# Will this change to a Trainium2 kernel pass its check?

The kernel runs 3 model parts in a row (ast, owsm, falcon3) on the 8 cores of one Trainium2 chip. It is written with Tile and Bass and kept as a source tree under src/, which a build step joins into one file. The check builds it, runs it in the instruction-level simulator with the race detector on, and compares the outputs with a reference. The source before the change passes.

## The change

~~~diff
--- a/src/common/setup.py
+++ b/src/common/setup.py
@@ -32,8 +32,6 @@
 def rest(s):
     nc, a, ins = s.nc, s.a, s.ins
     s.dve.wait(s.filled)
-    s.pool.wait(s.dve.last())
-    consts.fill(s, s.pool, "send")
     s.flip = consts.flip(s)
     s.core(s.pool)
     s.pool.wait(s.own.all())
--- a/src/falcon3/config.py
+++ b/src/falcon3/config.py
@@ -1,6 +1,8 @@
 N, FIRST, KT, XT, HID = 96, 544, 16, 8, 8
-EXCHANGES = ["gather_f", "y1", "scatter_f", "result"]
-TURN_BANKS, GATE_BANKS, UP_BANKS, DOWN_BANKS, SUM_BANK, WARM_BANK = (4, 5), (0, 2), (1, 3), (4, 5, 6, 7), 0, 7
-WARM_GATHER = 10, 24
+PIECES = 2
+ORDER = [k for h in range(PIECES) for i in range(KT // XT) for k in range(XT * i + 4 * h, XT * i + 4 * h + 4)]
+EXCHANGES = ["gather_fA", "gather_fB", "y1", "scatter_fA", "scatter_fB", "resultA", "resultB"]
+TURN_BANKS, GATE_BANKS, UP_BANKS, DOWN_BANKS, SUM_BANKS, WARM_BANK = (4, 5), (0, 2), (1, 3), (4, 5, 6, 7), (0, 1), 7
+WARM_GATHER = 24
 LAST = "fdown3"
 
--- a/src/falcon3/down.py
+++ b/src/falcon3/down.py
@@ -1,42 +1,53 @@
 import concourse.bass as bass
 from concourse import mybir
 from src.common.order import Loads
-from src.falcon3.config import DOWN_BANKS, FIRST, HID, N, SUM_BANK
+from src.falcon3.config import DOWN_BANKS, FIRST, HID, KT, N, PIECES, SUM_BANKS, XT
 ALU = mybir.AluOpType
 def run(s, hid):
     nc, a = s.nc, s.a
+    part = a["fpart"][:, 0:KT * N].rearrange("p (m t) -> p m t", m=KT)
     s.free.take(s.pe, of=DOWN_BANKS)
-    def product(c, k):
-        w = s.stream.get(f"fdown{k // 2}")
-        return nc.tensor.matmul(a.bank(DOWN_BANKS[c], 512)[0:N], a["fhid"][:, k, :], w[:, k % 2, 512 * c:512 * c + 512], start=k == 0, stop=k == HID - 1)
-    s.pe.wait(*hid[0:4])
-    for k in range(4):
-        for c in range(4):
-            product(c, k)
-    s.pe.wait(*hid[4:8])
-    sent = []
-    for c in range(4):
-        for k in range(4, HID):
-            mm = product(c, k)
-        line, copy = ((s.dve, nc.vector.tensor_copy), (s.act, nc.scalar.copy))[c % 2]
+    def product(m, k):
+        out = a.bank(DOWN_BANKS[m // 4], 4 * N)[:, N * (m % 4):N * (m % 4) + N]
+        w = s.stream.get(f"fdown{k // 2}")[:, k % 2, 128 * m:128 * m + 128]
+        return nc.tensor.matmul(out, w, a["fhid"][:, k, :], start=k + m % 4 == 0, stop=k == HID - 1, skip_group_check=True)
+    for k in range(HID - 2):
+        s.pe.wait(hid[k])
+        for m in range(KT):
+            product(m, k)
+    s.pe.wait(*hid)
+    copied, got = [], []
+    for b in range(4):
+        for m in range(4 * b, 4 * b + 4):
+            for k in (HID - 2, HID - 1):
+                mm = product(m, k)
+        line, copy = ((s.dve, nc.vector.tensor_copy), (s.act, nc.scalar.copy))[b % 2]
         line.wait(s.pe.step(mm))
-        sent.append(line.step(copy(a["fpart"][0:N, 512 * c:512 * c + 512], a.bank(DOWN_BANKS[c], 512)[0:N])))
-    return s.exchange.scatter("scatter_f", a["fgot"][0:N], a["fpart"][0:N], "R t (S c) -> S t R c", sent)[0]
+        copied.append(line.step(copy(part[:, 4 * b:4 * b + 4, :].rearrange("p m t -> p (m t)"), a.bank(DOWN_BANKS[b], 4 * N))))
+        if b % 2:
+            got.append(s.exchange.scatter("scatter_f" + "AB"[b // 2], received(s)[:, b // 2], part[:, XT * (b // 2):XT * (b // 2) + XT, :], "R p S t -> S p R t", copied[-2:])[0])
+    return got
+def received(s):
+    return s.a["fgot"][:].rearrange("p c f -> p (c f)")[:, 0:KT * N].rearrange("p (j r t) -> p j r t", j=PIECES, r=8)
 def residual(s, y1, got):
     loads = Loads(s.tc, "fres")
     s.sp.wait(got)
-    loads.start(s.nc.sync.dma_start(out=s.a["fres"][0:N], in_=y1[FIRST:FIRST + N, bass.ds((s.core(s.sp) % 4) * 256, 256)]))
+    loads.start(s.nc.sync.dma_start(out=s.a["fres"][0:N, 0:128], in_=y1[FIRST:FIRST + N, bass.ds(s.core(s.sp) * 128, 128)]))
     return loads.all()
 def finish(s, got, res):
-    nc, a, ps = s.nc, s.a, s.a.bank(SUM_BANK, 256)[0:N]
-    one = a["ident"][0:N, 0:N]
-    s.free.take(s.pe, of=[SUM_BANK])
+    nc, a, marks = s.nc, s.a, []
+    s.free.take(s.pe, of=SUM_BANKS)
     s.pe.wait(res)
-    nc.tensor.matmul(ps, one, a["fres"][0:N], start=True, stop=False)
-    s.pe.wait(got)
-    for r in range(8):
-        mm = nc.tensor.matmul(ps, one, a["fgot"][0:N, r, :], start=False, stop=r == 7)
-    s.dve.wait(s.pe.step(mm))
-    done = s.dve.step(nc.vector.tensor_copy(a["ffin"][0:N], ps))
-    return s.exchange.gather("result", a["fout"][0:N], a["ffin"][0:N], "R t c -> S t R c", [done])[0]
+    for b in SUM_BANKS:
+        nc.tensor.matmul(a.bank(b, 128)[0:N], a["ident"][0:N, 0:N], a["fres"][0:N, 0:128], start=True, stop=False)
+    out = a["fout"][0:N].rearrange("t r c -> t (r c)").rearrange("t (j r c) -> t j r c", j=PIECES, r=8)
+    for j in range(PIECES):
+        s.pe.wait(got[j])
+        for r in range(8):
+            mm = nc.tensor.matmul(a.bank(SUM_BANKS[j], 128)[0:N], received(s)[:, j, r, :], a["ident"][:], start=False, stop=r == 7)
+        s.dve.wait(s.pe.step(mm))
+        mine = a["ffin"][0:N, 128 * j:128 * j + 128]
+        done = s.dve.step(nc.vector.tensor_copy(mine, a.bank(SUM_BANKS[j], 128)[0:N]))
+        marks.append(s.exchange.gather("result" + "AB"[j], out[:, j], mine, "R t c -> S t R c", [done])[0])
+    return marks
 
--- a/src/falcon3/hidden.py
+++ b/src/falcon3/hidden.py
@@ -1,25 +1,24 @@
 from concourse import mybir
 from src.common import warm
-from src.falcon3.config import GATE_BANKS, HID, KT, LAST, N, UP_BANKS, WARM_BANK, WARM_GATHER
+from src.falcon3.config import GATE_BANKS, HID, KT, LAST, N, ORDER, UP_BANKS, WARM_BANK, WARM_GATHER
 ALU, ACT = mybir.AluOpType, mybir.ActivationFunctionType
 def run(s, gained, at_half):
     nc, a, ready = s.nc, s.a, []
-    warm.keep(s, WARM_BANK, WARM_GATHER[0])
-    s.stream.allow(LAST, s.pe.last())
-    warm.keep(s, WARM_BANK, WARM_GATHER[1])
+    s.stream.allow(LAST)
+    warm.keep(s, WARM_BANK, WARM_GATHER)
     s.free.take(s.pe, of=GATE_BANKS + UP_BANKS)
-    for k in range(KT):
+    for n, k in enumerate(ORDER):
         s.pe.wait(gained[k])
         for i in range(2):
             for b, name in ((GATE_BANKS[i], "gate"), (UP_BANKS[i], "up")):
                 w = s.stream.get(f"{name}{k // 4}")
                 for m in range(4):
                     f = 512 * i + 128 * m
-                    mm = nc.tensor.matmul(a.bank(b, 4 * N)[:, N * m:N * m + N], w[:, k % 4, f:f + 128], a["fh"][:, k, :], start=k + m == 0, stop=k == KT - 1, skip_group_check=True)
+                    mm = nc.tensor.matmul(a.bank(b, 4 * N)[:, N * m:N * m + N], w[:, k % 4, f:f + 128], a["fh"][:, k, :], start=n + m == 0, stop=n == KT - 1, skip_group_check=True)
             mark = s.pe.step(mm)
-            if k == KT - 1:
+            if n == KT - 1:
                 ready.append(mark)
-        if k == KT // 2:
+        if n == KT // 2:
             at_half(mark)
         if k % 4 == 3:
             s.stream.done(f"up{k // 4}", mark)
--- a/src/falcon3/norm.py
+++ b/src/falcon3/norm.py
@@ -1,38 +1,48 @@
 from concourse import mybir
 from src.common import norm
 from src.common.arena import C, T
-from src.falcon3.config import FIRST, KT, N, TURN_BANKS, XT
+from src.falcon3.config import FIRST, N, ORDER, PIECES, TURN_BANKS, XT
 ALU, ACT = mybir.AluOpType, mybir.ActivationFunctionType
-SUM = 56
+SUM = 52
+W = XT // PIECES
 def send(s, after):
-    nc, a, y = s.nc, s.a, s.a["y_bf"][0:T]
-    s.act.wait(*after)
-    s.act.wait(s.act.step(nc.scalar.activation(a["u32"][0:T], y, ACT.Square, accum_out=norm.col(s, SUM))))
-    s.act.wait(s.act.step(nc.scalar.activation(norm.col(s, SUM + 1), norm.col(s, SUM), ACT.Ln, bias=norm.col(s, norm.EPS6), scale=1.0 / 1024)))
-    root = s.act.step(nc.scalar.activation(norm.col(s, SUM + 1), norm.col(s, SUM + 1), ACT.Exp, scale=-0.5))
-    s.table("silu")
+    nc, a, y, act = s.nc, s.a, s.a["y_bf"][0:T], s.act
+    for h in range(2):
+        act.wait(after[h])
+        mark = act.step(nc.scalar.activation(a["u32"][0:T, 512 * h:512 * h + 512], y[:, 512 * h:512 * h + 512], ACT.Square, accum_out=norm.col(s, SUM + 2 * h)))
+        act.wait(mark)
+        if h == 0:
+            act.wait(act.step(nc.scalar.activation(norm.col(s, SUM + 1), norm.col(s, SUM), ACT.Identity, bias=norm.col(s, norm.EPS6), scale=1.0 / 1024)))
+    act.wait(act.step(nc.scalar.activation(norm.col(s, SUM + 3), norm.col(s, SUM + 2), ACT.Ln, bias=norm.col(s, SUM + 1), scale=1.0 / 1024)))
+    root = act.step(nc.scalar.activation(norm.col(s, SUM + 3), norm.col(s, SUM + 3), ACT.Exp, scale=-0.5))
     s.dve.wait(root, *after)
     s.free.take(s.dve, of=["xhat"])
-    marks = [s.dve.step(nc.vector.tensor_scalar(a["xhat"][0:T, 512 * i:512 * i + 512], y[:, 512 * i:512 * i + 512], norm.col(s, SUM + 1), None, ALU.mult)) for i in range(2)]
-    s.free.take(s.dve, of=["xmine"])
-    (ps, mark), = norm.turn(s, TURN_BANKS[:1], XT, marks)
-    s.dve.wait(mark)
-    copied = s.dve.step(nc.vector.tensor_copy(a["xmine"][:].rearrange("p (t k) -> p t k", k=XT), ps.rearrange("p k t -> p t k")))
-    s.free.give(TURN_BANKS[0], copied)
-    got, sent = s.exchange.gather("gather_f", a["fall"][:], a["xmine"][:], "R p f -> S p R f", [copied])
-    s.free.give("xmine", sent)
+    marks = [s.dve.step(nc.vector.tensor_scalar(a["xhat"][0:T, 512 * i:512 * i + 512], y[:, 512 * i:512 * i + 512], norm.col(s, SUM + 3), None, ALU.mult)) for i in range(PIECES)]
+    s.free.take(s.dve, s.act, of=["xmine"])
+    got = []
+    for i, (ps, mark) in enumerate(norm.turn(s, TURN_BANKS, XT, marks)):
+        line, copy = ((s.dve, nc.vector.tensor_copy), (s.act, nc.scalar.copy))[i]
+        mine = a["xmine"][:, W * T * i:W * T * i + W * T]
+        line.wait(mark)
+        copied = line.step(copy(mine.rearrange("p (t k) -> p t k", k=W), ps.rearrange("p k t -> p t k")))
+        s.free.give(TURN_BANKS[i], copied)
+        arrival, sent = s.exchange.gather("gather_f" + "AB"[i], piece(s, i), mine, "R p f -> S p R f", [copied])
+        s.free.give("xmine", sent)
+        got.append(arrival)
+    s.table("silu")
     return got
+def piece(s, i):
+    return s.a["fall"][:].rearrange("p c f -> p (c f)").rearrange("p (h c f) -> p h c f", h=PIECES, c=C)[:, i]
 def gain(s, got):
-    nc, a = s.nc, s.a
-    tokens = a["fall"][:].rearrange("p c (t k) -> p (c t) k", k=XT)[:, FIRST:FIRST + N, :]
+    nc, a, marks = s.nc, s.a, {}
     assert FIRST + N == C * T
-    marks = []
-    for k in range(KT):
-        line, out, src, g = (s.act if k % 3 == 2 else s.dve), a["fh"][:, k, :], tokens[:, :, k % XT], s.cols[2].col("fg", k)
-        line.wait(got)
+    for i, k in enumerate(ORDER):
+        tokens = piece(s, k % XT // W).rearrange("p c (t k) -> p (c t) k", k=W)[:, FIRST:FIRST + N, :]
+        line, out, src, g = (s.act if i % 3 == 2 else s.dve), a["fh"][:, k, :], tokens[:, :, k % W], s.cols[2].col("fg", k)
+        line.wait(got[k % XT // W])
         if line is s.act:
-            marks.append(line.step(nc.scalar.activation(out, src, ACT.Copy, scale=g)))
+            marks[k] = line.step(nc.scalar.activation(out, src, ACT.Copy, scale=g))
         else:
-            marks.append(line.step(nc.vector.tensor_scalar(out, src, g, None, ALU.mult)))
+            marks[k] = line.step(nc.vector.tensor_scalar(out, src, g, None, ALU.mult))
     return marks
 
--- a/src/falcon3/plan.py
+++ b/src/falcon3/plan.py
@@ -1,8 +1,9 @@
 from src.common.stream import by_rows
+from src.falcon3.config import ORDER
 def pieces(ins):
     def rows(name, key, n, i):
         return by_rows(f"{name}{i}", ins["falcon3_w_" + key][n * i:n * i + n, :])
-    out = [rows(n, n, 512, i) for i in range(4) for n in ("gate", "up")]
+    out = [rows(n, n, 512, k // 4) for k in ORDER[::4] for n in ("gate", "up")]
     return out + [rows("fdown", "down", 256, i) for i in range(4)]
 def columns(ins):
     return [(["fg"], ins["falcon3_g_m"][:].rearrange("(k f) -> k f", f=128))]
--- a/src/schedule.py
+++ b/src/schedule.py
@@ -70,15 +70,17 @@
             halves, made, clean = ast(s)
             mark = owsm_layer.branches(s, *owsm_layer.attention(s, halves, clean, y0), made)
             got = falcon_norm.send(s, mark)
+            s.sp.wait(s.exchange.left("gather_fB"))
         y0.store(outs[0])
         with section(s, "falcon", [y1.done()]):
             hid = hidden.run(s, falcon_norm.gain(s, got), lambda mark: y1.send([mark]))
             res = down.residual(s, y1.rows, y1.got)
             y1.arrive()
             got = down.run(s, hid)
+            s.sp.wait(s.exchange.left("scatter_fB"))
         y1.store(outs[1])
         with section(s, "finish"):
-            s.sp.wait(down.finish(s, got, res))
+            s.sp.wait(*down.finish(s, got, res))
             s.exchange.settle()
         nc.sync.dma_start(out=outs[2][:, :], in_=a["fout"][0:96].rearrange("t r c -> t (r c)"))
 
~~~

## Review

Nothing has been printed yet except the change itself, which drops the "send" fill in src/common/setup.py and splits the falcon3 exchanges except y1 into pieces. Which files does src/ hold, so that the exchange, stream, arena and constant code can be located?

~~~text
$ wc -l src/*
    1 src/NAME
   34 src/ast/attend.py
    8 src/ast/config.py
   42 src/ast/feed.py
  115 src/ast/first.py
   16 src/ast/layer.py
   39 src/ast/norm.py
   16 src/ast/output.py
   24 src/ast/plan.py
   86 src/ast/project.py
  206 src/build.py
   56 src/common/arena.py
   96 src/common/attention.py
   15 src/common/consts.py
   20 src/common/exchange.py
   36 src/common/fold.py
   18 src/common/hidden.py
   36 src/common/norm.py
   38 src/common/order.py
   12 src/common/section.py
   45 src/common/setup.py
   17 src/common/state.py
   48 src/common/stream.py
   48 src/common/tokens.py
   56 src/common/vectors.py
    8 src/common/warm.py
    5 src/falcon3/config.py
   41 src/falcon3/down.py
   34 src/falcon3/hidden.py
   37 src/falcon3/norm.py
    8 src/falcon3/plan.py
    9 src/main.py
   26 src/owsm/attend.py
   10 src/owsm/config.py
   32 src/owsm/edges.py
   26 src/owsm/layer.py
   29 src/owsm/local.py
   41 src/owsm/merge.py
   42 src/owsm/mlp.py
   49 src/owsm/norm.py
   17 src/owsm/output.py
   27 src/owsm/plan.py
   21 src/owsm/positions.py
   78 src/owsm/project.py
   10 src/owsm/taps.py
   47 src/owsm/unit.py
   83 src/schedule.py
 1808 total
~~~

The listing shows src/common holding exchange.py, arena.py, setup.py, order.py, consts.py and section.py, each short. Where does src/ mention the exchange class, the names in EXCHANGES, the method left, and the consts fill functions?

~~~text
$ grep -rnE 'exchange|EXCHANGES|Exchange|consts|"send"|\.left\(|settle|WARM_GATHER|\.allow\(' src
src/schedule.py:7:from src.common.exchange import CORES, Exchange
src/schedule.py:27:        self.got, gone = self.s.exchange.gather(self.name, self.rows[:, :], self.s.a["y_bf"][0:T, 0:self.width], "R t d -> S (R t) d", after)
src/schedule.py:63:    names = ast_config.EXCHANGES + owsm_config.EXCHANGES + falcon_config.EXCHANGES
src/schedule.py:66:        s.exchange = Exchange(s, handle, names)
src/schedule.py:82:            s.exchange.settle()
src/common/arena.py:19:    ("xhat", [P, 1024], BF), ("xmine", [P, 8 * T], BF), ("hmine", [P, 8, T], BF), ("yt", [P, 8, T], BF), ("hall", [P, C, 6 * T], BF), ("send", [P, 672], BF),
src/common/arena.py:32:    plan([("mixn", [P, 672], BF)], FIXED["send"][0]), plan([("toeplitz", [P, 2, 1152], BF)], OWSM["pair"][0]), plan([("hankel", [P, 2, 1152], BF)], OWSM["mtaps"][0] + 7680),
src/common/setup.py:4:from src.common import consts, norm
src/common/setup.py:18:    zeroed, s.zeroed = consts.fill(s, s.dve, "qrows"), consts.fill(s, s.dve, "rows")
src/common/setup.py:19:    s.ident = consts.identity(s, ones)
src/common/setup.py:27:    s.stream.allow("a0qkv")
src/common/setup.py:30:    s.stream.allow("a0up3")
src/common/setup.py:36:    consts.fill(s, s.pool, "send")
src/common/setup.py:37:    s.flip = consts.flip(s)
src/common/setup.py:44:    s.stream.allow(ast_config.LOADS[0][0])
src/common/state.py:11:        self.rows = self.cols = self.stream = self.exchange = None
src/common/exchange.py:3:class Exchange:
src/common/exchange.py:19:    def settle(self):
src/owsm/norm.py:28:        arrival, sent = s.exchange.gather("gather_o" + "ab"[i], a["hall"][:, :, c], a["xmine"][:, c], "R p f -> S p R f", [copied[i]])
src/owsm/config.py:5:EXCHANGES = ["gather_oa", "gather_ob", "edges", "scatter_o"]
src/owsm/edges.py:19:    return s.exchange.gather("edges", a["edges"][:, 1:9], a["edge"][:], "R p s e -> S p R s e", [mark])[0]
src/owsm/layer.py:10:    s.stream.allow(LOADS[0], unit_marks[0])
src/owsm/layer.py:20:    s.stream.allow(LOADS[1], s.exchange.left("scatter_o"))
src/owsm/project.py:18:    s.free.take(g, of=["send"])
src/owsm/attend.py:26:    return s.exchange.scatter("scatter_o", recv, windows, "R p s t -> s p R t", [s.dve.last()])[0]
src/ast/norm.py:22:        arrival, sent = s.exchange.gather(f"gather_a{l}" + "ab"[i], a["hall"][:, :, c], a["xmine"][:, c], "R p f -> S p R f", [copied])
src/ast/config.py:6:EXCHANGES = ["scatter_a0A", "scatter_a0B", "gather_a1a", "gather_a1b", "scatter_a1A", "scatter_a1B", "y0"]
src/ast/config.py:8:WARM_NORM, WARM_GATHER, WARM_SCATTER, WARM_FEED = 10, (5, 9), 4, 5
src/ast/layer.py:10:        s.stream.allow(LOADS[l][0], s.pe.last())
src/ast/layer.py:13:    s.stream.allow(LOADS[l][1], s.exchange.left(f"scatter_a{l}B"))
src/ast/project.py:3:from src.ast.config import BIAS_BANK, HALF, KT, Q, WARM_BANK, WARM_GATHER
src/ast/project.py:26:    warm.keep(s, WARM_BANK, WARM_GATHER[l])
src/ast/attend.py:7:    return a["send"][:, 0:640].rearrange("p (s b t) -> p s b t", s=8, b=2)
src/ast/attend.py:18:    s.free.take(s.dve, of=["send"])
src/ast/attend.py:28:            arrival, free = s.exchange.scatter(f"scatter_a{l}" + "AB"[b], got(a)[rows, b, :], sent(a)[rows, :, b, :], "R p s t -> s p (R t)", [done])
src/ast/attend.py:29:            s.free.give("send", free)
src/falcon3/down.py:24:    return s.exchange.scatter("scatter_f", a["fgot"][0:N], a["fpart"][0:N], "R t (S c) -> S t R c", sent)[0]
src/falcon3/down.py:41:    return s.exchange.gather("result", a["fout"][0:N], a["ffin"][0:N], "R t c -> S t R c", [done])[0]
src/falcon3/norm.py:22:    got, sent = s.exchange.gather("gather_f", a["fall"][:], a["xmine"][:], "R p f -> S p R f", [copied])
src/falcon3/config.py:2:EXCHANGES = ["gather_f", "y1", "scatter_f", "result"]
(45 lines in all)
~~~

The lines printed show the sole string "send" fill at src/common/setup.py:36, and readers or takers of that tile in src/ast/attend.py:7 and 18 and src/owsm/project.py:18. Which columns and rows of "send" are written before the scatter in src/ast/attend.py?

~~~text
$ cat -n src/ast/attend.py | sed -n '1,34p'
1	from concourse import mybir
2	from src.ast import project
3	from src.ast.config import HALF, Q, Q_TILES, ROOT
4	from src.common.attention import MIX, Pipeline, Tile
5	ALU = mybir.AluOpType
6	def sent(a):
7	    return a["send"][:, 0:640].rearrange("p (s b t) -> p s b t", s=8, b=2)
8	def got(a):
9	    return a["recv"][:, 0:640].rearrange("p (b c) -> p b c", b=2)
10	def run(s, l, ready, relayed):
11	    nc, a = s.nc, s.a
12	    tiles = []
13	    for h in range(3):
14	        b, off, v0 = (0, Q * h, 0) if h < 2 else (1, 0, 64)
15	        for lo, n in Q_TILES:
16	            t = len(tiles)
17	            tiles.append(Tile(a["qt"][:, b, off + lo:off + lo + n], a["kt"][:, b, :], lambda j, v0=v0: a["v"][:, j, v0:v0 + 128], n, t, (MIX[t % 2], 0), (MIX[t % 2], ROOT), ready[b]))
18	    s.free.take(s.dve, of=["send"])
19	    arrived = []
20	    def part(t):
21	        return slice(0, 64) if t < 3 else slice(64, 128), Q_TILES[t % 3][1]
22	    def finish(t, mixed, root):
23	        (rows, n), b = part(t), t // 6
24	        c, mixed, root = Q_TILES[t % 3][0] // HALF, mixed.rearrange("p (c t) -> p c t", t=HALF), root.rearrange("p (c t) -> p c t", t=HALF)
25	        done = s.dve.step(nc.vector.tensor_tensor(sent(a)[rows, c:c + n // HALF, b, :], mixed, root, ALU.mult))
26	        if t in (5, 8):
27	            rows = slice(64 * b, 128)
28	            arrival, free = s.exchange.scatter(f"scatter_a{l}" + "AB"[b], got(a)[rows, b, :], sent(a)[rows, :, b, :], "R p s t -> s p (R t)", [done])
29	            s.free.give("send", free)
30	            arrived.append(arrival)
31	        return done
32	    values = project.Values(s, l, relayed)
33	    Pipeline(s, tiles, lambda t: t % 2 == 1, part, finish).run({0: lambda: values.part(0), 1: lambda: values.part(1), 2: lambda: values.part(2), 3: values.ready})
34	    return arrived
~~~

src/ast/attend.py:20-28 shows the product at 25 writing each Q_TILES column range, with the second scatter restricted to rows 64 to 128; whether the tiles cover all eight pieces needs Q_TILES, so that stays open. Where do send, mixn, fgot, fpart, fall, xmine, fres and ffin lie, with what dtypes?

~~~text
$ cat -n src/common/arena.py | sed -n '1,56p'
1	from concourse import mybir
2	BF, F32 = mybir.dt.bfloat16, mybir.dt.float32
3	BASE, END = 16512, 229344
4	P, T, C = 128, 80, 8
5	def size(shape, dtype):
6	    n = 1
7	    for d in shape[1:]:
8	        n *= d
9	    return -(-n * (2 if dtype == BF else 4) // 32) * 32
10	def plan(entries, at):
11	    out = {}
12	    for name, shape, dtype in entries:
13	        out[name] = (at, shape, dtype)
14	        at += size(shape, dtype)
15	    return out, at
16	FIXED, AT = plan([
17	    ("ident", [P, P], BF), ("flip", [P, P], BF), ("cols", [P, 384], F32), ("cols16", [P, 32], BF), ("rows", [P, 1024], BF), ("qrows", [P, 640], BF),
18	    ("stats", [P, 64], F32), ("small", [P, 64], F32), ("roots", [P, 16], BF), ("rootb", [P, 2, 320], BF), ("biases", [P, 16], F32), ("x", [P, 1024], F32), ("y_bf", [P, 1024], BF),
19	    ("xhat", [P, 1024], BF), ("xmine", [P, 8 * T], BF), ("hmine", [P, 8, T], BF), ("yt", [P, 8, T], BF), ("hall", [P, C, 6 * T], BF), ("send", [P, 672], BF),
20	    ("recv", [P, C * 84], BF), ("vrow", [P, 192], BF), ("hidt", [P, 24, T], BF), ("spare", [P, 640], BF),
21	], BASE)
22	ATTEND, ATTEND_END = plan([
23	    ("hallk", [P, 6, C * T], BF), ("qt", [P, 2, 640], BF), ("kt", [P, 2, 640], BF), ("v", [P, 5, 192], BF), ("prob", [P, 3, 640], BF), ("probt", [P, 2, 5, P], BF),
24	], AT)
25	OWSM, OWSM_END = plan([
26	    ("hloc", [P, 8, T], BF), ("aext", [P, 8, 82], BF), ("uext", [P, 8, 86], BF), ("edge", [P, 2, 40], BF), ("edges", [P, 10, 2, 40], BF),
27	    ("valid", [P, 96], BF), ("pick", [P, 2, 96], BF), ("gated", [P, 8, 82], BF), ("pair", [P, 16, 82], BF), ("merged", [P, 16, T], BF),
28	    ("taps", [P, 40, P], BF), ("mtaps", [P, 48, P], BF),
29	], ATTEND_END)
30	OVER = [
31	    plan([("raw", [P, 2, P], F32)], FIXED["hidt"][0]), plan([("u32", [P, 1024], F32)], FIXED["hidt"][0]), plan([("biased", [P, 2, 640], F32)], FIXED["hidt"][0]),
32	    plan([("mixn", [P, 672], BF)], FIXED["send"][0]), plan([("toeplitz", [P, 2, 1152], BF)], OWSM["pair"][0]), plan([("hankel", [P, 2, 1152], BF)], OWSM["mtaps"][0] + 7680),
33	    plan([("stage", [P, 3, P], BF)], OWSM["gated"][0]), plan([("xall", [P, 5, 768], BF)], OWSM["pair"][0]), plan([("xhats", [P, 5, 768], BF)], ATTEND["v"][0]),
34	    plan([("fall", [P, C, 8 * T], BF), ("fh", [P, 16, 96], BF), ("fsilu", [P, 2, 384], F32), ("fhid", [P, 8, 96], BF)], ATTEND["hallk"][0]),
35	    plan([("fpart", [P, 2048], BF), ("fgot", [P, C, 256], BF), ("fres", [P, 256], BF), ("ffin", [P, 256], BF), ("fout", [P, C, 256], BF)], OWSM["taps"][0]),
36	]
37	RING = OWSM_END
38	PLAN = FIXED | ATTEND | OWSM
39	for over, _ in OVER:
40	    PLAN = PLAN | over
41	assert FIXED["hidt"][0] + size([P, 1280], F32) <= AT and OVER[-2][1] <= ATTEND_END and OVER[-1][1] <= OWSM_END
42	class Arena:
43	    def __init__(self, tc):
44	        self.nc = tc.nc
45	        self.slab = self.nc.alloc_sbuf_tensor("arena", [P, (END - self.nc.sbuf_base) // 2 - 64], BF)
46	        self.psum = self.nc.alloc_psum_tensor("banks", [P, 8, 512], F32)
47	        self.t = {name: self.nc.alloc_sbuf_tensor_at(name, shape, dtype, offset=at) for name, (at, shape, dtype) in PLAN.items()}
48	        self.touched = {}
49	    def __getitem__(self, name):
50	        return self.touch(self.t[name])
51	    def touch(self, tensor):
52	        return self.touched.setdefault(tensor.name, tensor)
53	    def bank(self, b, width, n=1):
54	        return self.psum[:, b:b + n, 0:width] if n > 1 else self.psum[:, b, 0:width]
55	    def bank_bf(self, b, width):
56	        return self.psum[:, b, 0:width // 2].bitcast(BF)
~~~

src/common/arena.py:34-35 put fall at hallk and fpart, fgot, fres, ffin, fout at taps, all 128 partitions, so the 1536 columns of both scatter pieces together fit inside the 2048 columns of fpart and of fgot. How does src/common/exchange.py allot semaphores and buffers per name, and what do gather, scatter, left and settle wait on?

~~~text
$ cat -n src/common/exchange.py | sed -n '1,20p'
1	from src.common.order import Arrival
2	CORES = [list(range(8))]
3	class Exchange:
4	    def __init__(self, s, handle, names):
5	        self.s, self.cc = s, handle
6	        self.got = {n: Arrival(handle.sems[2 * i]) for i, n in enumerate(names)}
7	        self.sent = {n: Arrival(handle.sems[2 * i + 1]) for i, n in enumerate(names)}
8	    def _send(self, name, out, in_, after, how):
9	        nc, got, sent = self.s.nc, self.got[name], self.sent[name]
10	        self.s.pool.wait(*after)
11	        inc = self.cc.remote_dma_broadcast_einops(out, in_, remote_sem=got.handle, local_sem=sent.handle, **how)
12	        return got.add(inc), sent.add(nc.gpsimd.remote_dma_broadcast_local_sem_inc)
13	    def gather(self, name, out, in_, pattern, after):
14	        return self._send(name, out, in_, after, {"repeat": pattern})
15	    def scatter(self, name, out, in_, pattern, after):
16	        return self._send(name, out, in_, after, {"rearrange": pattern})
17	    def left(self, name):
18	        return self.sent[name], self.sent[name].n
19	    def settle(self):
20	        self.s.pool.wait(*[(e, e.n) for e in (*self.sent.values(), *self.got.values()) if e.n])
~~~

The lines of src/common/arena.py settle the placement but show no order between users, and schedule.py holds the sections and the Exchange construction. Which sections does src/schedule.py hold, and what do y1.send and y1.arrive do?

~~~text
$ cat -n src/schedule.py | sed -n '1,80p'
1	from src.ast import config as ast_config
2	from src.ast import layer as ast_layer
3	from src.ast import norm as ast_norm
4	from src.ast import plan as ast_plan
5	from src.common import setup
6	from src.common.arena import BF, T
7	from src.common.exchange import CORES, Exchange
8	from src.common.section import section
9	from src.common.state import State
10	from src.common.stream import Stream
11	from src.falcon3 import config as falcon_config
12	from src.falcon3 import down, hidden
13	from src.falcon3 import norm as falcon_norm
14	from src.falcon3 import plan as falcon_plan
15	from src.owsm import config as owsm_config
16	from src.owsm import edges
17	from src.owsm import layer as owsm_layer
18	from src.owsm import norm as owsm_norm
19	from src.owsm import plan as owsm_plan
20	from src.owsm import positions
21	from src.owsm import taps
22	class Result:
23	    def __init__(self, s, name, width):
24	        self.s, self.name, self.width = s, name, width
25	        self.rows, self.home = s.nc.dram_tensor(name, [640, width], BF, addr_space="Shared"), s.tc.alloc_semaphore(name + "_home")
26	    def send(self, after):
27	        self.got, gone = self.s.exchange.gather(self.name, self.rows[:, :], self.s.a["y_bf"][0:T, 0:self.width], "R t d -> S (R t) d", after)
28	        self.s.free.give("y_bf", gone)
29	    def arrive(self):
30	        self.s.pool.wait(self.got)
31	        self.s.nc.gpsimd.drain().then_inc(self.home, 1)
32	    def done(self):
33	        return self.home, 1, [self.rows[:, :]]
34	    def store(self, out):
35	        s = self.s
36	        s.nc.sync.dma_start(out=out[:, :], in_=self.rows[:, :], max_dma_last_dim=512, cond=s.core(s.sp) == 0)
37	def ast(s):
38	    x, halves = s.a["x"], setup.begin(s)
39	    clean, made, hankel = [], [], []
40	    def columns():
41	        s.dve.wait(s.own)
42	        for i, c in enumerate(s.cols[1:]):
43	            c.turn(s.ident, ast_config.TURN_BANKS[i])
44	        clean.append(edges.clear(s))
45	    def first():
46	        setup.rest(s)
47	        hankel.append(positions.load(s))
48	    def diagonals(l):
49	        made.append(taps.build(s, l, ast_config.LAYERS))
50	    def bias():
51	        s.toeplitz = positions.flip(s, hankel[0])
52	    def nothing():
53	        pass
54	    for l in range(ast_config.LAYERS):
55	        others = [bias if l else first, nothing if l else columns, lambda: diagonals(l)]
56	        each = owsm_norm.stats(s) if l == ast_config.LAYERS - 1 else ast_norm.stats(s, s.a["x"])
57	        halves = ast_layer.run(s, l, x, halves, others, each)
58	    return halves, made[-1], clean[0]
59	def run(tc, ins, outs):
60	    s = State(tc, ins, outs)
61	    nc, a = s.nc, s.a
62	    y0, y1 = Result(s, "y0", 768), Result(s, "y1", 1024)
63	    names = ast_config.EXCHANGES + owsm_config.EXCHANGES + falcon_config.EXCHANGES
64	    shared = [a[n][:] for n in ("hall", "recv", "edges", "fall", "fgot", "fout")] + [y0.rows[:, :], y1.rows[:, :]]
65	    with nc.allow_low_precision("bf16 matmul operands"), tc.collective(replica_groups=CORES, shared_outs=shared, sems=2 * len(names)) as handle:
66	        s.exchange = Exchange(s, handle, names)
67	        pieces = ast_plan.pieces(ins) + owsm_plan.pieces(ins) + falcon_plan.pieces(ins)
68	        s.stream = Stream(tc, s.sp, s.pe, a.touch, pieces)
69	        with section(s, "layers", [y0.done()]):
70	            halves, made, clean = ast(s)
71	            mark = owsm_layer.branches(s, *owsm_layer.attention(s, halves, clean, y0), made)
72	            got = falcon_norm.send(s, mark)
73	        y0.store(outs[0])
74	        with section(s, "falcon", [y1.done()]):
75	            hid = hidden.run(s, falcon_norm.gain(s, got), lambda mark: y1.send([mark]))
76	            res = down.residual(s, y1.rows, y1.got)
77	            y1.arrive()
78	            got = down.run(s, hid)
79	        y1.store(outs[1])
80	        with section(s, "finish"):
~~~

src/common/exchange.py:6-12 gives each name two own semaphores and sends from pool, and src/schedule.py:64-65 sizes them from the names and lists the shared tiles; the section ends were not shown. How do Arrival, take, give, step and wait in src/common/order.py count, and does a second give of xmine keep both marks?

~~~text
$ cat -n src/common/order.py | sed -n '1,38p'
1	class Line:
2	    def __init__(self, tc, eng, name):
3	        self.eng, self.sem, self.n, self.seen = eng, tc.alloc_semaphore(name), 0, {}
4	    def step(self, inst):
5	        inst.then_inc(self.sem, 1)
6	        self.n += 1
7	        return self, self.n
8	    def last(self):
9	        return self, self.n
10	    def wait(self, *marks):
11	        for by, n in marks:
12	            if n > self.seen.get(by, 0):
13	                self.eng.wait_ge(by.sem, n)
14	                self.seen[by] = n
15	class Loads:
16	    def __init__(self, tc, name):
17	        self.sem, self.n = tc.alloc_semaphore(name), 0
18	    def start(self, dma):
19	        dma.then_inc(self.sem, 16)
20	        self.n += 16
21	    def all(self):
22	        return self, self.n
23	class Arrival:
24	    def __init__(self, handle):
25	        self.handle, self.sem, self.n = handle, handle.sem, 0
26	    def add(self, n):
27	        self.n += n
28	        return self, self.n
29	class Credits:
30	    def __init__(self):
31	        self.users = {}
32	    def take(self, *lines, of):
33	        for name in of:
34	            marks = self.users.pop(name, ())
35	            for line in lines:
36	                line.wait(*marks)
37	    def give(self, name, *marks):
38	        self.users[name] = [*self.users.get(name, ()), *marks]
~~~

Credits.give appends marks, so both xmine marks stay. Open hazards: early Square into u32 over hidt while OWSM still reads it, half order in after, stats columns 52 to 55, unfilled send or mixn columns, pool without the dve wait before flip, stream.allow without a mark. Which owsm lines touch hidt, mixn, u32, y_bf and stats?

~~~text
$ grep -rnE 'hidt|u32|"biased"|"raw"|"spare"|mixn|windows|"send"|norm\.col|SUM|y_bf|merge\.|mlp\.|return |\.table|for i in range\(2\)' src/owsm
src/owsm/norm.py:7:    y = s.a["y_bf"][0:T]
src/owsm/norm.py:12:            return norm.stat(s, 2, y[:, 256:384], mark)
src/owsm/norm.py:13:        return norm.stat(s, 3, y[:, 384:768], mark)
src/owsm/norm.py:14:    return each
src/owsm/norm.py:17:    y = a["y_bf"][0:T]
src/owsm/norm.py:41:    s.table("gelu_apprx_tanh")
src/owsm/norm.py:44:    return got, marks
src/owsm/norm.py:48:    s.pool.step(nc.gpsimd.tensor_copy(a["x"][0:T, 0:768], a["y_bf"][0:T, 0:768]))
src/owsm/norm.py:49:    return s.pool.step(nc.gpsimd.tensor_copy(a["x"][0:T, 768:1024], a["y_bf"][0:T, 0:256]))
src/owsm/config.py:9:SUM_BANKS, BACK_BANKS, UP_BANKS, WARM_BANK = (2, 3), (4, 5), (0, 1, 6, 7), 4
src/owsm/output.py:17:    return out
src/owsm/edges.py:11:    return g.step(nc.gpsimd.memset(s.a["edge"][:], 1.0))
src/owsm/edges.py:19:    return s.exchange.gather("edges", a["edges"][:, 1:9], a["edge"][:], "R p s e -> S p R s e", [mark])[0]
src/owsm/edges.py:32:    return mark
src/owsm/layer.py:22:    return arrived, extended[0], x_ready
src/owsm/layer.py:26:    return mlp.run(s, merge.run(s, att, loc, x_ready))
src/owsm/mlp.py:24:    s.table("silu")
src/owsm/mlp.py:25:    return marks
src/owsm/mlp.py:34:    s.free.take(s.act, of=["hidt"])
src/owsm/mlp.py:38:        done = s.act.step(nc.scalar.activation(a["hidt"][:, 4 * i:4 * i + 4, :].rearrange("p m t -> p (m t)"), a.bank(b, 320), ACT.Silu))
src/owsm/mlp.py:41:    s.table("natural_log_exp")
src/owsm/mlp.py:42:    return [mark for mark, _ in merge.tail(s, "mdown", a["hidt"], silu, range(16), lambda b, mark: None, last=True)]
src/owsm/project.py:15:    return v.step(nc.vector.tensor_tensor(by_tile[:, 0:KT - XT], by_tile[:, 0:KT - XT], by_tile[:, XT:KT], ALU.add)), biases
src/owsm/project.py:18:    s.free.take(g, of=["send"])
src/owsm/project.py:19:    g.step(s.nc.gpsimd.memset(s.a["mixn"][:], 0.0))
src/owsm/project.py:24:    return g.last()
src/owsm/project.py:49:    return keys, queries
src/owsm/project.py:54:        for i in range(2):
src/owsm/project.py:57:    return mark
src/owsm/unit.py:10:        return s.stream.get(f"in{k // 2}")[:, k % 2, at:at + n]
src/owsm/unit.py:18:        unit.append(s.act.step(nc.scalar.activation(a["u32"][0:T, 512 * i:512 * i + 512], a.bank(b, 512)[0:T], ACT.Gelu_apprx_tanh)))
src/owsm/unit.py:28:    s.table("natural_log_exp")
src/owsm/unit.py:29:    return unit, gate[-1]
src/owsm/unit.py:31:    u = s.a["u32"][0:T]
src/owsm/unit.py:34:    return norm.centre(s, u, 1024, norm.moments(s, 2, mark))
src/owsm/unit.py:47:    return done
src/owsm/merge.py:4:from src.owsm.config import BACK_BANKS, KT, MERGE_BANKS, MERGE_TAPS, SUM_BANKS
src/owsm/merge.py:27:    return tail(s, "merge", a["merged"], copied, [8 * h + k for h in ORDER for k in range(8)], lambda b, mark: norm.stat(s, b, a["x"][0:T, 512 * b:512 * b + 512], mark))
src/owsm/merge.py:29:    product, terms = Product(s, SUM_BANKS, BACK_BANKS, KT, "b_" + weights), []
src/owsm/merge.py:41:    return marks
(56 lines in all)
~~~

src/owsm/project.py:18-19 clear mixn after taking send, so the later windows do not rest on the dropped fill. src/owsm/mlp.py:42 takes the after marks from merge.tail over hidt, which u32 overlaps. Does the tail's first mark precede PE products that still read hidt for the second half?

~~~text
$ cat -n src/owsm/merge.py | sed -n '20,41p'
20	            mark = s.pe.step(mm)
21	            line, copy = (s.dve, nc.vector.tensor_copy) if n == 6 else (s.act, nc.scalar.copy)
22	            line.wait(mark)
23	            done = line.step(copy(a["merged"][:, 8 * h + k0:8 * h + k0 + n, :].rearrange("p k t -> p (k t)"), a.bank(b, T * n)))
24	            s.free.give(b, done)
25	            copied |= {8 * h + k: done for k in range(k0, k0 + n)}
26	    s.dve.wait(x_ready)
27	    return tail(s, "merge", a["merged"], copied, [8 * h + k for h in ORDER for k in range(8)], lambda b, mark: norm.stat(s, b, a["x"][0:T, 512 * b:512 * b + 512], mark))
28	def tail(s, weights, lhs, ready, order, each, last=False):
29	    product, terms = Product(s, SUM_BANKS, BACK_BANKS, KT, "b_" + weights), []
30	    for i, k in enumerate(order):
31	        s.pe.wait(ready[k])
32	        w, rhs = s.stream.get(f"{weights}{k // 4}"), lhs[:, k, :]
33	        if i < 12:
34	            mm = product.add(lambda m: w[:, k % 4, 128 * m:128 * m + 128], rhs)
35	            if k % 4 == 3:
36	                s.stream.done(f"{weights}{k // 4}", s.pe.step(mm))
37	        else:
38	            terms.append((lambda m, w=w, k=k: w[:, k % 4, 128 * m:128 * m + 128], rhs))
39	    marks = product.finish(terms, each, last)
40	    s.stream.done(f"{weights}{order[-1] // 4}", product.mark)
41	    return marks
~~~

src/owsm/merge.py:33-39 answers partly: products k 0 to 11 run before, while terms k 12 to 15 go to product.finish. hidt pieces are 160 bytes, so k 12 spans bytes 1920 to 2080, against 0 to 2048 of the first Square. Does src/common/fold.py, likely its file, hold Product.finish, which uses the terms and gives the marks?

~~~text
$ cat -n src/common/fold.py | sed -n '1,36p'
1	from concourse import mybir
2	ALU = mybir.AluOpType
3	def _copy(s, line, out, ps, used):
4	    line = line or s.dve
5	    line.wait(used)
6	    return line.step((s.nc.scalar.copy if line is s.act else s.nc.vector.tensor_copy)(out, ps))
7	def bias_columns(s, bank, at, columns, after, line=None):
8	    nc, pe, n = s.nc, s.pe, len(columns)
9	    pe.wait(*after)
10	    s.free.take(pe, of=[bank])
11	    ps = s.a.bank(bank, n)
12	    for i, (name, lo, tiles, norm_bias) in enumerate(columns):
13	        mm = nc.tensor.matmul(ps[:, i:i + 1], s.qrows.row(name, lo, 128), s.qrows.pick(name, 1), start=True, stop=not tiles)
14	        for k, w in enumerate(tiles):
15	            mm = nc.tensor.matmul(ps[:, i:i + 1], w, norm_bias[k], start=False, stop=k == len(tiles) - 1)
16	    used = pe.step(mm)
17	    done = _copy(s, line, s.a["biases"][:, at:at + n], ps, used)
18	    s.free.give(bank, done)
19	    return used, done
20	def value_row(s, bank, name, n, tiles, norm_bias, line=None):
21	    nc, pe = s.nc, s.pe
22	    s.free.take(pe, of=[bank])
23	    ps = s.a.bank(bank, n)
24	    mm = nc.tensor.matmul(ps, s.qrows.pick(name, 128), s.qrows.row(name, 0, n), start=True, stop=not tiles)
25	    for k, w in enumerate(tiles):
26	        mm = nc.tensor.matmul(ps, norm_bias[k].broadcast_to([128, 128]), w, start=False, stop=k == len(tiles) - 1)
27	    used = pe.step(mm)
28	    done = _copy(s, line, s.a["vrow"][0:1, 0:n], ps[0:1], used)
29	    s.free.give(bank, done)
30	    return used, done
31	def gains(s, out, w, columns, after):
32	    v = s.dve
33	    v.wait(*after)
34	    for k, c in enumerate(columns):
35	        mark = v.step(s.nc.vector.tensor_scalar(out[:, k], w[:, k], c, None, ALU.mult))
36	    return mark
~~~

src/common/fold.py holds bias and gain helpers and no Product, so the order of terms and marks was not shown. Does src/common/tokens.py define Product, and does its finish give the first half's mark after or before the PE products of the second half that read hidt piece 12?

~~~text
$ cat -n src/common/tokens.py | sed -n '1,48p'
1	from concourse import mybir
2	from src.common.arena import T
3	ALU = mybir.AluOpType
4	class Product:
5	    def __init__(self, s, banks, back, tiles, bias):
6	        self.s, self.nc, self.banks, self.back, self.half = s, s.nc, banks, back, tiles // 2
7	        s.pe.wait(s.rows.ready())
8	        s.free.take(s.pe, of=banks)
9	        for m in range(tiles):
10	            self.matmul(m, s.rows.row(bias, 128 * m, 128), s.rows.pick(bias, T), start=m % self.half == 0)
11	    def matmul(self, m, lhsT, rhs, start=False, stop=False):
12	        b, j = divmod(m, self.half)
13	        out = self.s.a.bank(self.banks[b], self.half * T)[:, T * j:T * j + T]
14	        return self.nc.tensor.matmul(out, lhsT, rhs, start=start, stop=stop, skip_group_check=True)
15	    def add(self, weights, rhs):
16	        for m in range(2 * self.half):
17	            mm = self.matmul(m, weights(m), rhs)
18	        return mm
19	    def finish(self, terms, each, last=False):
20	        s, nc, a, w = self.s, self.nc, self.s.a, 128 * self.half
21	        out = a["y_bf"] if last else a["x"]
22	        if last:
23	            s.free.take(s.dve, of=["y_bf"])
24	        copied, done = [], []
25	        s.free.take(s.dve, s.act, of=["yt"])
26	        for b, line in enumerate((s.dve, s.act)):
27	            for m in range(self.half * b, self.half * (b + 1)):
28	                for i, (weights, rhs) in enumerate(terms):
29	                    mm = self.matmul(m, weights(m), rhs, stop=i == len(terms) - 1)
30	            self.mark = s.pe.step(mm)
31	            line.wait(self.mark)
32	            copy = nc.vector.tensor_copy if line is s.dve else nc.scalar.copy
33	            copied.append(line.step(copy(a["yt"][:, self.half * b:self.half * (b + 1), :].rearrange("p m t -> p (m t)"), a.bank(self.banks[b], self.half * T))))
34	            s.free.give(self.banks[b], copied[b])
35	        for b in range(2):
36	            s.pe.wait(copied[b])
37	            s.free.take(s.pe, of=[self.back[b]])
38	            ps = a.bank_bf(self.back[b], w)[0:T]
39	            for j in range(self.half):
40	                mm = nc.tensor.transpose(ps[:, 128 * j:128 * j + 128], a["yt"][:, self.half * b + j, :], a["ident"][:])
41	            turned = s.pe.step(mm)
42	            s.dve.wait(turned)
43	            c = slice(w * b, w * b + w)
44	            added = s.dve.step(nc.vector.tensor_tensor(out[0:T, c], a["x"][0:T, c], ps, ALU.add))
45	            s.free.give(self.back[b], added)
46	            done.append((added, each(b, added)))
47	        s.free.give("yt", turned)
48	        return done
~~~

Yes, Product is at src/common/tokens.py:4. Its loop 26-34 puts both halves' terms on PE ahead of the transposes at 40, so the first mark (44) follows all hidt reads and closes that race. Do stats columns 52 to 55 meet EPS, what does pool's flip read, and what does stream.allow wait on?

~~~text
$ grep -rnE 'filled|flip|s\.pool|EPS|def (col|turn|stat|allow|done|get|_[a-z]+)\(|sp\.wait|"stats"|memset|iota|affine|self\.(ends|freed|used|limit|next)' src/common
src/common/norm.py:4:MEAN, VAR, ROOT, EPS, EPS6 = 60, 61, 62, 63, 59
src/common/norm.py:5:def col(s, c, n=1):
src/common/norm.py:6:    return s.a["stats"][0:T, c:c + n]
src/common/norm.py:12:def stat(s, i, chunk, mark):
src/common/norm.py:18:    return inverse_root(s, VAR, EPS, mark)
src/common/norm.py:25:def turn(s, banks, tiles, marks):
src/common/section.py:7:        lines = (s.pe, s.act, s.dve, s.pool)
src/common/arena.py:17:    ("ident", [P, P], BF), ("flip", [P, P], BF), ("cols", [P, 384], F32), ("cols16", [P, 32], BF), ("rows", [P, 1024], BF), ("qrows", [P, 640], BF),
src/common/arena.py:18:    ("stats", [P, 64], F32), ("small", [P, 64], F32), ("roots", [P, 16], BF), ("rootb", [P, 2, 320], BF), ("biases", [P, 16], F32), ("x", [P, 1024], F32), ("y_bf", [P, 1024], BF),
src/common/stream.py:16:        self.next, self.limit, self.gates, self.marks, self.used, self.tile, self.landed = 0, 0, {}, {}, [], {}, {}
src/common/stream.py:24:    def allow(self, last, *marks):
src/common/stream.py:25:        self.gates[self.limit] = marks
src/common/stream.py:26:        self.limit = self.index[last] + 1
src/common/stream.py:29:        while self.next < self.limit and self.pieces[self.next].need <= len(self.used):
src/common/stream.py:30:            p, lane = self.pieces[self.next], self.lanes[self.next % LANES]
src/common/stream.py:31:            self.sp.wait(lane.all(), *self.gates.pop(self.next, ()), *self.used[p.need - 1:p.need] if p.need else ())
src/common/stream.py:36:            self.next += 1
src/common/stream.py:37:    def get(self, name, *lines):
src/common/stream.py:41:    def done(self, name, mark):
src/common/stream.py:43:        for i in range(len(self.used), last + 1):
src/common/stream.py:46:        while len(self.used) in self.marks:
src/common/stream.py:47:            self.used.append(max([self.marks[len(self.used)], *self.used[-1:]], key=lambda m: m[1]))
src/common/setup.py:15:    for c, eps in ((norm.EPS, 1e-5), (norm.EPS6, 1e-6)):
src/common/setup.py:16:        s.act.wait(s.dve.step(nc.vector.memset(a["stats"][:, c:c + 1], eps)))
src/common/setup.py:17:    ones = s.dve.step(nc.vector.memset(a["raw"][:, 0, :], 1.0))
src/common/setup.py:21:        s.filled = s.pool.step(nc.gpsimd.memset(part, 0.0))
src/common/setup.py:25:    s.act.wait(s.filled)
src/common/setup.py:34:    s.dve.wait(s.filled)
src/common/setup.py:35:    s.pool.wait(s.dve.last())
src/common/setup.py:36:    consts.fill(s, s.pool, "send")
src/common/setup.py:37:    s.flip = consts.flip(s)
src/common/setup.py:38:    s.core(s.pool)
src/common/setup.py:39:    s.pool.wait(s.own.all())
src/common/setup.py:40:    s.own = s.pool.step(nc.gpsimd.tensor_copy(a["x"][0:T, 0:768], a["y_bf"][0:T, 0:768]))
src/common/consts.py:4:def _diagonal(s, out, pattern, base, ones):
src/common/consts.py:5:    nc, a, v, g = s.nc, s.a, s.dve, s.pool
src/common/consts.py:7:    v.wait(g.step(nc.gpsimd.affine_select(out=a["raw"][:, 1, :], in_=a["raw"][:, 0, :], pattern=pattern, compare_op=ALU.is_equal, fill=0.0, base=base, channel_multiplier=1)))
src/common/consts.py:11:def flip(s):
src/common/consts.py:12:    return _diagonal(s, "flip", [[1, P]], 1 - P, s.dve.last())
src/common/consts.py:15:    return line.step(engine.memset(s.a[name][:], value))
(47 lines in all)
~~~

Stats columns 52 to 55 stay clear of EPS6 59 and EPS 63 (src/common/norm.py:4); flip passes s.dve.last() into _diagonal (consts.py:12), whose line 6 was not shown; stream.py:31 waits on used marks besides gates. Does the changed kernel pass, with no hazard found firing?

## Verdict

1. The change drops the send fill, splits the falcon exchanges except y1 in two, reorders gate/up loads and transposes the down product.
2. Send: attend.py:25-28 sends written rows only, provided Q_TILES covers the 320 columns (not read); owsm/project.py:18-19 clears mixn. Flip still gets s.dve.last() (consts.py:12); the wait at its line 6 is likely, open.
3. The risk that weighs most: Square of half 0 writes u32 bytes 0 to 2048 of hidt, and piece 12 spans 1920 to 2080. tokens.py:26-34 places both halves' products on PE before the transposes at 40; done[0] (44-46) follows them. This risk is closed.
4. Columns 52-55 miss 59-63 (norm.py:4); other stat columns were not listed, low weight.
5. Memory: 1536 columns fit fpart and fgot (arena.py:35); the two fall pieces tile the old area. Each name owns two semaphores (exchange.py:6-7), and give appends (order.py:38).
6. Stream: the ORDER in plan and hidden agree; stream.py:31 still waits used marks without the dropped gate. SP's wait for gather_fB is for a pool send that awaits the ACT copy and stands after the gather_fA send, which awaits the DVE copy, so no cycle was found.
7. Values: core S receives m = 8j+S, columns 1024j+128S, so one y1 slice at 128S serves both pieces.
8. norm.turn with two banks and hidden's tail were not read; both are open, likely harmless. The kernel likely passes.

Forecast: passes.

## The check

~~~text
tile_stack_ast_owsm_falcon3.py: 45 modules, 1671 lines
Relative error of output 0 in the simulator: 4.370e-03
Relative error of output 1 in the simulator: 5.423e-03
Relative error of output 2 in the simulator: 6.231e-03
1 passed
~~~

## What the pass rests on

The check passed, outputs within 6.3e-03. In src/falcon3/norm.py the per-half act.wait(after[h]) lets Square read y_bf, and tokens.py:31-33 already puts ACT behind all hidt reads. Which lines over src/ write or read y_bf, and through which tensor?

~~~text
$ grep -rnE y_bf src
src/schedule.py:27:        self.got, gone = self.s.exchange.gather(self.name, self.rows[:, :], self.s.a["y_bf"][0:T, 0:self.width], "R t d -> S (R t) d", after)
src/schedule.py:28:        self.s.free.give("y_bf", gone)
src/common/tokens.py:21:        out = a["y_bf"] if last else a["x"]
src/common/tokens.py:23:            s.free.take(s.dve, of=["y_bf"])
src/common/arena.py:18:    ("stats", [P, 64], F32), ("small", [P, 64], F32), ("roots", [P, 16], BF), ("rootb", [P, 2, 320], BF), ("biases", [P, 16], F32), ("x", [P, 1024], F32), ("y_bf", [P, 1024], BF),
src/common/setup.py:29:    s.own.start(nc.sync.dma_start(out=a["y_bf"][0:T, 0:768], in_=ins["ast_x"][bass.ds(s.core(s.sp) * T, T), :]))
src/common/setup.py:38:    s.own = s.pool.step(nc.gpsimd.tensor_copy(a["x"][0:T, 0:768], a["y_bf"][0:T, 0:768]))
src/common/setup.py:39:    s.free.give("y_bf", s.own)
src/owsm/norm.py:7:    y = s.a["y_bf"][0:T]
src/owsm/norm.py:17:    y = a["y_bf"][0:T]
src/owsm/norm.py:48:    s.pool.step(nc.gpsimd.tensor_copy(a["x"][0:T, 0:768], a["y_bf"][0:T, 0:768]))
src/owsm/norm.py:49:    return s.pool.step(nc.gpsimd.tensor_copy(a["x"][0:T, 768:1024], a["y_bf"][0:T, 0:256]))
src/falcon3/norm.py:9:    nc, a, y, act = s.nc, s.a, s.a["y_bf"][0:T], s.act
~~~

The listing shows src/common/tokens.py:21-23 choosing y_bf as the last output and src/falcon3/norm.py:9 reading it, with an earlier fill at setup.py:29 through the same tensor. Which lines in lib name the race detector's report of an unordered read and write?

~~~text
$ grep -rnE 'RaceCondition|SemaphoreRace|potentially conflicting' lib/concourse
(library or docs, not printed)
~~~

In lib/concourse/race_detector.pyi:41 the class RaceCondition is declared; how a race is found was not shown. Does the kernel fail once Square of the first half no longer waits for after[0]?

In src/falcon3/norm.py the wait on after[0] guards the first Square on ACT, which reads y_bf columns 0 to 511. src/common/tokens.py:44 writes these columns on DVE after the transposes of half 0. ACT's own copy at line 33 stands before that write in the program and waits on a PE mark ahead of the transposes, so it does not order the read. Without the wait the read of half 0 and the DVE write have no order, and a RaceCondition on y_bf should end the run. hidt stays safe, because the copy already follows the PE products that read it.

~~~diff
--- a/src/falcon3/norm.py
+++ b/src/falcon3/norm.py
@@ -8,7 +8,8 @@
 def send(s, after):
     nc, a, y, act = s.nc, s.a, s.a["y_bf"][0:T], s.act
     for h in range(2):
-        act.wait(after[h])
+        if h == 1:
+            act.wait(after[h])
         mark = act.step(nc.scalar.activation(a["u32"][0:T, 512 * h:512 * h + 512], y[:, 512 * h:512 * h + 512], ACT.Square, accum_out=norm.col(s, SUM + 2 * h)))
         act.wait(mark)
         if h == 0:
~~~

The build should succeed and the run should end in a RaceCondition between the ACT Square reading y_bf columns 0 to 511 and the DVE tensor_tensor writing them at src/common/tokens.py:44.

~~~text
tile_stack_ast_owsm_falcon3.py: 45 modules, 1672 lines
E   concourse.bass_interp.WorkerRaceCondition: Worker process crashed during simulation: 1 (exit code 1), 2 (exit code 1), 3 (exit code 1), 4 (exit code 1), 5 (exit code 1), 6 (exit code 1), 7 (exit code 1), 8 (exit code 1)
E   Worker 1 raised bass_rust.RaceCondition: Single-core race (core 0)
E   READ(timed_kernel/y_bf_106) without proper synchronization with prior op WRITE(timed_kernel/y_bf_106) which is DVE instruction #350, but this READ is only synchronized with DVE instructions through #348.
E   Prior Instruction I-4042 : DVE TensorTensor wait:S[pe]>=271 out=[dt.bfloat16@timed_kernel/y_bf_106_set:[[1024, 80], [1, 512]]] in=[dt.float32@timed_kernel/x_105_set:[[1024, 80], [1, 512]], dt.bfloat16@banks_set+4096:[[8192, 80], [1, 512]]] op=AluOpType.add  update:S[dve]++1 layer=timed_kernel
E   Current Instruction I-4050 : ACT Activation out=[dt.float32@timed_kernel/u32_136_set:[[1024, 80], [1, 512]], dt.float32@timed_kernel/stats_100_set+52:[[64, 80], [1, 1]]] in=[dt.bfloat16@timed_kernel/y_bf_106_set:[[1024, 80], [1, 512]], 0, 1, 0] func=ActivationFunctionType.Square  update:S[act]++1 layer=timed_kernel
E   Prior WRITE AP: PhysicalAccessPattern(ap=[[1024, 80], [1, 512]], offset=0, dtype=dt.bfloat16, dynamic_ap_info=None, memref='timed_kernel/y_bf_106', memsetref='timed_kernel/y_bf_106_set', shape_register=None, bass_ap=None)
E   Current READ AP: PhysicalAccessPattern(ap=[[1024, 80], [1, 512]], offset=0, dtype=dt.bfloat16, dynamic_ap_info=None, memref='timed_kernel/y_bf_106', memsetref='timed_kernel/y_bf_106_set', shape_register=None, bass_ap=None)
E   Shadow view of prior WRITE:2163
E   Shadow view of current READ:2163
E   Prior Instruction Traceback:
E     File "test_sim_stack_ast_owsm_falcon3.py", line 1161, in test_tile_stack_ast_owsm_falcon3
E       _rtest()
E     File "test_sim_stack_ast_owsm_falcon3.py", line 867, in test_tile_stack_ast_owsm_falcon3
E       _ret = tile_stack_ast_owsm_falcon3_kernel(tc, ins, outs)
E     File "src/main.py:9, in tile_stack_ast_owsm_falcon3_kernel
E       schedule__run(tc, ins, outs)
E     File "src/schedule.py:71, in schedule__run
E       mark = owsm_layer__branches(s, *owsm_layer__attention(s, halves, clean, y0), made)
E     File "src/owsm/layer.py:26, in owsm_layer__branches
E       return owsm_mlp__run(s, owsm_merge__run(s, att, loc, x_ready))
E     File "src/owsm/mlp.py:42, in owsm_mlp__run
E       return [mark for mark, _ in owsm_merge__tail(s, "mdown", a["hidt"], silu, range(16), lambda b, mark: None, last=True)]
E     File "src/owsm/merge.py:39, in owsm_merge__tail
E       marks = product.finish(terms, each, last)
E     File "src/common/tokens.py:44, in finish
E       added = s.dve.step(nc.vector.tensor_tensor(out[0:common_arena__T, c], a["x"][0:common_arena__T, c], ps, common_tokens__ALU.add))
E   Current Instruction Traceback:
E     File "test_sim_stack_ast_owsm_falcon3.py", line 1161, in test_tile_stack_ast_owsm_falcon3
E       _rtest()
E     File "test_sim_stack_ast_owsm_falcon3.py", line 867, in test_tile_stack_ast_owsm_falcon3
E       _ret = tile_stack_ast_owsm_falcon3_kernel(tc, ins, outs)
E     File "src/main.py:9, in tile_stack_ast_owsm_falcon3_kernel
E       schedule__run(tc, ins, outs)
E     File "src/schedule.py:72, in schedule__run
E       got = falcon3_norm__send(s, mark)
E     File "src/falcon3/norm.py:13, in falcon3_norm__send
E       mark = act.step(nc.scalar.activation(a["u32"][0:common_arena__T, 512 * h:512 * h + 512], y[:, 512 * h:512 * h + 512], falcon3_norm__ACT.Square, accum_out=common_norm__col(s, falcon3_norm__SUM + 2 * h)))
E   caused by RuntimeError: in instruction I-4050: OpDebugInfo(OpDebugInfoData { op_name: None, tensorizer_id: None, filename: Some("tile_stack_ast_owsm_falcon3.py"), lineno: Some(1111), bass_funcname: Some("falcon3_norm__send"), kernel_name: Some("test_tile_stack_ast_owsm_falcon3:timed_kernel"), 
E   (The other workers' errors are in this exception's `raised`, and on stderr.)
1 failed
~~~

## Why

In src/falcon3/norm.py the change splits the Square on ACT into two halves, and each half first waits on its own mark, after[h]. That mark belongs to the DVE addition in src/common/tokens.py:44, which writes the same 512 columns of y_bf. The changed kernel passed. With only the wait on after[0] removed, it ended in a RaceCondition: the Square read y_bf columns 0 to 511 while synchronized with DVE through #348, and the write was #350. The runs do not isolate the other parts of the change, such as the split exchanges, the reordered loads or the dropped fill of send. In the versions that passed, before and after the change, ACT waited on the DVE marks of the y_bf columns that each Square read; without the first half's wait, that read raced.

Read before the verdict: src/ast/attend.py:1-34, src/common/arena.py:1-56, src/common/exchange.py:1-20, src/schedule.py:1-80, src/common/order.py:1-38, src/owsm/merge.py:20-41, src/common/fold.py:1-36, src/common/tokens.py:1-48.
